# Will this change to a Trainium2 kernel pass its check?

The kernel runs 3 model parts in a row (granite350, mixerl, yuan) on the 8 cores of one Trainium2 chip. It is written with Tile and Bass and kept as a source tree under src/, which a build step joins into one file. The check builds it, runs it in the instruction-level simulator with the race detector on, and compares the outputs with a reference. The source before the change passes.

## The change

~~~diff
--- a/src/common/exchange.py
+++ b/src/common/exchange.py
@@ -22,7 +22,7 @@
             rank = core % 8
             if rank:
                 peer = get_cc_xor_peer_info(core, rank)
-                self.cc.remote_dma(out[:, rank, :], src, remote_sem=sem, pid=peer.peer_pid, routing_id=peer.peer_routing_id, dma_engine_mask=peer.peer_dma_mask)
+                self.cc.remote_dma(out[:, rank - 1, :], src, remote_sem=sem, pid=peer.peer_pid, routing_id=peer.peer_routing_id, dma_engine_mask=peer.peer_dma_mask)
             else:
                 masks = [get_cc_xor_peer_info(core + r, r).peer_dma_mask for r in range(1, 8)]
                 self.cc.wait_inc(sem, sum(bin(m).count("1") for m in masks), acquire=[out])
--- a/src/granite350/attention.py
+++ b/src/granite350/attention.py
@@ -18,34 +18,33 @@
         scores.unit(S, nc, k, 0, t)
     S.pe.wait(*st.ready[1][0])
     scores.rows(S, nc, k, 0)
-    nothing = [lambda: None]
+    nothing = lambda: None
     for kv in range(4):
-        units = [lambda t=t: scores.unit(S, nc, k, kv + 1, t) for t in scores.ORDER]
-        if kv == 0:
-            between = nothing + units + [lambda: (scores.rows(S, nc, k, 1), project(S, nc, k))]
-        elif kv == 1:
-            between = [lambda: turn(S, nc, k)] + units + [lambda: scores.rows(S, nc, k, 2)]
-        elif kv == 2:
-            between = units + nothing + [lambda: scores.rows(S, nc, k, 3)]
-        else:
-            between = nothing + [lambda: flip(S, nc, k, 0)] + 4 * nothing
+        u = [lambda t=t: scores.unit(S, nc, k, kv + 1, t) for t in scores.ORDER]
+        rows = lambda: scores.rows(S, nc, k, kv + 1)
+        between = [
+            [nothing, lambda: project(S, nc, k), u[0], u[1], lambda: (u[2](), u[3]()), rows],
+            [lambda: turn(S, nc, k), u[0], u[1], u[2], u[3], rows],
+            [u[0], u[1], u[2], u[3], rows, nothing],
+            [nothing, lambda: flip(S, nc, k, 0), nothing, nothing, nothing, nothing],
+        ][kv]
         probs.head(S, nc, k, kv, between)
     nc.scalar.preload_act_table(ACT.Silu)
     S.leave(S.pe, m.hT, k.stream.tiles["w_q1"], m.kall, m.kT, m.qT, m.mrow, m.vx, m.qr, m.mixN, c.ident, c.mask, c.maskT, c.zeros, *m.p)
-    S.leave(S.act, m.kT, m.qT, *m.p)
-    S.leave(S.dve, m.kT, m.qT, m.mrow, m.mixN, m.mixT, m.small, m.rope_a, m.rope_b, k.cos, k.sin)
-    S.leave(S.pool, m.qr, m.rope_a, m.rope_b)
+    S.leave(S.act, m.kT, m.qT, m.q2, m.small, *m.p)
+    S.leave(S.dve, m.kT, m.qT, m.mrow, m.mixN, m.mixT, m.small)
+    S.leave(S.pool, m.qr, m.q2, m.rope_a, m.rope_b, k.cos, k.sin)
 def project(S, nc, k):
     st = k.attn
-    S.pe.wait(S.dve, st.max_done[6])
-    st.rotated = query.second(S, nc, k, 1)
-    st.bank1 = S.dve.n
+    S.pe.wait(S.dve, st.max_done[3])
+    st.bank3, st.rotated = query.second(S, nc, k, 3)
+    st.ready[1].append(st.bank3)
 def turn(S, nc, k):
     st = k.attn
     S.pe.wait(S.dve, st.max_done[7])
     marks = keys.turn(S, nc, k, 1, 0)
     marks += [query.turn(S, nc, k, kv, kv, st.rotated) for kv in (2, 3)]
-    st.ready[2] = st.ready[3] = [*marks, (S.dve, st.bank1)]
+    st.ready[2] = st.ready[3] = marks
 def flip(S, nc, k, kp):
     m, c, st = k.g, k.consts, k.attn
     S.pe.wait(S.dve, st.max_done[15])
--- a/src/granite350/plan.py
+++ b/src/granite350/plan.py
@@ -32,8 +32,9 @@
         hid=[at("mixN", f"hid{i}", [128, 512], at=1024 * i) for i in range(2)],
         junk=at("qT", "junk", [128, 1024]),
         part=at("part", "part", [128, 1024]),
-        xr=ar.place("g_xr", [128, 1026], BF, RECV + 36352),
-        got=ar.place("g_got", [128, 1024], BF, RECV + 36352 + 2080),
+        q2=at("xo", "q2", [128, 512], F32),
+        xr=ar.place("g_xr", [128, 1026], BF, RECV + 36928),
+        got=ar.place("g_got", [128, 1024], BF, RECV + 36928 + 2080),
         kall=ar.place("g_kall", [128, 8, 256], BF, RECV),
         vall=ar.place("g_vall", [128, 8, 256], BF, RECV + 4096),
     )
--- a/src/granite350/query.py
+++ b/src/granite350/query.py
@@ -1,6 +1,6 @@
 from src.common import transpose, warm
 from src.common.matmul import accumulate
-from src.common.types import BF
+from src.common.types import ACT, ALU, BF
 from src.granite350 import rope
 def first(S, nc, k):
     m, ar = k.g, k.arena
@@ -14,9 +14,15 @@
     S.leave(S.dve, m.rope_a, m.rope_b, m.qr, m.qT, m.small, k.cos, k.sin, ar.pairs[0], ar.pairs[3])
     S.leave(S.act, m.qT, ar.pairs[3])
 def second(S, nc, k, bank):
-    S.dve.wait(S.pe, project(S, nc, k, 1, bank))
-    S.pool.wait(S.dve, S.dve.mark(products(nc, k, 1, bank)))
-    return S.pool, S.pool.mark(combine(nc.gpsimd, k, 1))
+    m = k.g
+    S.act.wait(S.pe, project(S, nc, k, 1, bank))
+    emptied = S.act.mark(nc.scalar.activation(m.q2[:], k.arena.bank(bank), ACT.Copy, scale=k.r1))
+    S.pool.wait(S.act, emptied)
+    q, half = m.q2[:].rearrange("p (h e) -> p h e", e=32), slice(512, 1024)
+    for out, table in ((m.rope_a, k.cos), (m.rope_b, k.sin)):
+        last = nc.gpsimd.tensor_tensor(out[:, half].rearrange("p (h e) -> p h e", e=32), q, table[:].unsqueeze(1).broadcast_to((128, 16, 32)), op=ALU.mult)
+    S.pool.settle(last)
+    return (S.act, emptied), (S.pool, S.pool.mark(combine(nc.gpsimd, k, 1)))
 def project(S, nc, k, n, bank):
     wq = k.stream.tiles[f"w_q{n}"]
     return accumulate(S, nc, k.arena.bank(bank), [(k.g.hT[:, i, :], wq[:, i, :]) for i in range(8)])
--- a/src/mixerl/channels.py
+++ b/src/mixerl/channels.py
@@ -1,18 +1,18 @@
 from src.common import norms, transpose
 from src.common.matmul import accumulate
-from src.common.types import ACT, BF
+from src.common.types import ACT, BF, F32
 from src.mixerl import config as C
 NORM_BANKS = (4, 5, 0)
 def norm(S, nc, k, tiles):
     m, c, ar = k.m, k.consts, k.arena
     stats = {j: m.small[:, 16 * j : 16 * j + 16] for j in tiles}
-    power = {}
     for j in tiles:
-        S.pool.wait(S.dve, norms.mean_var(S, nc, m.x2full[:, :, j, :], stats[j]))
-        power[j] = norms.rsqrt(S, nc, stats[j][:, 13:14], stats[j][:, 13:14], 1.0, C.EPS, c.half[:])
+        last = nc.vector.bn_aggr(stats[j][:, 12:14], m.x2full[:, :, 384 + 12 * j : 396 + 12 * j].bitcast(F32))
+    S.pool.wait(S.dve, S.dve.mark(last))
+    var = m.small[:, 16 * tiles[0] : 16 * tiles[-1] + 16].rearrange("p (j s) -> p j s", s=16)[:, :, 13]
+    S.dve.wait(S.pool, norms.rsqrt(S, nc, var, var, 1.0, C.EPS, c.half[:].broadcast_to((128, len(tiles)))))
     for j in tiles:
-        S.dve.wait(S.pool, power[j])
-        h = S.dve.mark(norms.apply(nc, m.hj[j][:].rearrange("p (c f) -> p c f", c=8), m.x2full[:, :, j, :], stats[j]))
+        h = S.dve.mark(norms.apply(nc, m.hj[j][:].rearrange("p (c f) -> p c f", c=8), m.x2full[:, :, 128 * j : 128 * j + 128], stats[j]))
         S.pe.wait(S.dve, h)
         out = ar.bank(NORM_BANKS[j]).bitcast(BF)
         cols = m.hj[j][:].rearrange("p (q i) -> p i q", i=8)
--- a/src/mixerl/plan.py
+++ b/src/mixerl/plan.py
@@ -11,7 +11,7 @@
         hj=[at("kT", f"hj{i}", [128, 1024], at=2048 * i) for i in range(3)],
         hT=at("qT", "hT", [128, 8, 384], wide=True),
         gc=at("vx", "gc", [128, 4, 384]),
-        x2b=at("vx", "x2b", [128, 3, 128], at=3072),
+        x2b=at("vx", "x2b", [128, 420], at=3072),
         part=[at("rope_a", "part0", [128, 8, 2, 128]), at("hT", "part1", [128, 8, 1, 128])],
         gt=at("mixT", "gt", [128, 4, 128]),
         x2=at("part", "x2", [128, 3, 128], F32),
@@ -20,16 +20,20 @@
         b_up=at("small2", "b_up", [128, 4], F32, 256),
         xt=recv(8192, "xt", [128, 3, 128]),
         ht=recv(8960, "ht", [128, 3, 128]),
-        x2full=recv(9728, "x2full", [128, 8, 3, 128]),
-        got=[recv(15872, "got0", [128, 8, 2, 128]), recv(19968, "got1", [128, 8, 1, 128])],
-        y1=[recv(22016, "y1a", [128, 8, 2, 128]), recv(26112, "y1b", [128, 8, 1, 128])],
+        x2full=recv(9728, "x2full", [128, 8, 420]),
+        got=[recv(16448, "got0", [128, 8, 2, 128]), recv(20544, "got1", [128, 8, 1, 128])],
+        y1=[recv(22592, "y1a", [128, 8, 2, 128]), recv(26688, "y1b", [128, 8, 1, 128])],
     )
-def loads(stream, w):
+def loads(stream, w, *names):
     tok = [
         (w["w_tu0"].rearrange("(k p) n -> p k n", p=128), lambda t: t[:, 0:1536].rearrange("p (k n) -> p k n", k=3)),
         (w["w_td0"].rearrange("(k p) n -> p k n", p=128), lambda t: t[:, 1536:3072].rearrange("p (k n) -> p k n", k=4)),
     ]
-    stream.add("m_tok", [128, 3072], tok)
-    stream.add("m_up", [128, 8, 512], [(w["w_c0up"].rearrange("(p k) n -> p k n", p=128), lambda t: t[:])])
-    stream.add("m_down", [128, 4, 1024], [(w["w_c0down"].rearrange("(k p) n -> p k n", p=128), lambda t: t[:])])
+    every = {
+        "m_tok": ([128, 3072], tok),
+        "m_up": ([128, 8, 512], [(w["w_c0up"].rearrange("(p k) n -> p k n", p=128), lambda t: t[:])]),
+        "m_down": ([128, 4, 1024], [(w["w_c0down"].rearrange("(k p) n -> p k n", p=128), lambda t: t[:])]),
+    }
+    for name in names:
+        stream.add(name, *every[name])
 
--- a/src/mixerl/tokens.py
+++ b/src/mixerl/tokens.py
@@ -1,4 +1,4 @@
-from src.common.types import ACT, ALU
+from src.common.types import ACT, ALU, F32
 def run(S, nc, k):
     m, ar = k.m, k.arena
     for vec, op in ((k.g_t, ALU.mult), (k.b_t, ALU.add)):
@@ -22,7 +22,10 @@
                 done.append(S.pe.mark(last))
     for j in range(3):
         S.dve.wait(S.pe, done[j])
-        last = nc.vector.scalar_tensor_tensor(m.x2b[:, j, :], ar.bank(4 + j)[:, 0:128], k.b_td[:, j : j + 1], m.xt[:, j, :], op0=ALU.add, op1=ALU.add)
+        last = nc.vector.scalar_tensor_tensor(m.x2b[:, 128 * j : 128 * j + 128], ar.bank(4 + j)[:, 0:128], k.b_td[:, j : j + 1], m.xt[:, j, :], op0=ALU.add, op1=ALU.add)
+    S.dve.settle(last)
+    for j in range(3):
+        last = nc.vector.bn_stats(m.x2b[:, 384 + 12 * j : 396 + 12 * j].bitcast(F32), m.x2b[:, 128 * j : 128 * j + 128])
     S.dve.mark(last)
     S.leave(S.dve, m.x2b)
     for j in range(3):
--- a/src/schedule.py
+++ b/src/schedule.py
@@ -7,7 +7,7 @@
 from src.common.section import Beats
 from src.common.stream import Stream
 from src.common import warm
-from src.common.types import BF
+from src.common.types import BF, I32
 from src.granite350 import attention, front, mixout, mlp, query
 from src.granite350 import config as granite_config
 from src.granite350 import plan as granite_plan
@@ -41,8 +41,10 @@
     k.stream = Stream(ar, tc)
     granite_plan.loads(k.stream, k.w)
     yuan_plan.loads_in(k.stream, yw, range(0, 2))
-    mixer_plan.loads(k.stream, mw)
-    yuan_plan.loads_in(k.stream, yw, range(2, 8))
+    mixer_plan.loads(k.stream, mw, "m_tok", "m_up")
+    yuan_plan.loads_in(k.stream, yw, range(2, 6))
+    mixer_plan.loads(k.stream, mw, "m_down")
+    yuan_plan.loads_in(k.stream, yw, range(6, 8))
     yuan_plan.loads_down(k.stream, yw)
     k.beats = Beats(tc)
     k.sems = {n: tc.alloc_semaphore(f"in_{n}") for n in ("x", "cos", "sin", "gains", "late", "rows", *k.rows)}
@@ -72,14 +74,14 @@
             mixout.run(S, nc, k)
             mlp.own(S, nc, k)
         ex.pair(g.xr[:], g.xo[:])
-        k.stream.batch("y_in3", behind=(g.xr,), sent=(g.xo,))
+        k.stream.batch("y_in4", behind=(g.xr,), sent=(g.xo,))
         with k.beats.section("granite_other") as S:
             mlp.carry(k)
             S.act.wait(S.dve, c.turn_rows(S, nc, k.arena.bank(3)))
             mlp.hidden(S, nc, k, 1, lambda: yuan_fold.run(S, nc, k, (0, 1)))
             mlp.down(S, nc, k, lambda: yuan_fold.run(S, nc, k, (2, 3)))
+        k.stream.batch("y_in5")
         ex.pair(g.got[:], g.part[:])
-        k.stream.batch("y_in7")
         with k.beats.section("granite_rest") as S:
             mlp.rest(S, nc, k)
         with k.beats.section("granite_output") as S:
@@ -95,8 +97,8 @@
         fold(k, 4, 5)
         with k.beats.section("mixer_tokens") as S:
             tokens.run(S, nc, k)
-        ex.send(m.x2full[:].rearrange("p c j f -> p c (j f)"), m.x2b[:].rearrange("p j f -> p (j f)"), repeat="R p f -> S p R f")
-        fold(k, 5, 7)
+        ex.send(m.x2full[:].bitcast(I32), m.x2b[:].bitcast(I32), repeat="R p f -> S p R f")
+        fold(k, 5, 6)
         waiting(k, 6, 60)
         k.stream.batch("y_down2", behind=(m.x2full,), sent=(m.x2b,))
         with k.beats.section("mixer_channels") as S:
@@ -104,7 +106,7 @@
         ex.send(flat(m.got[0]), flat(m.part[0], True), rearrange="R p (S f) -> S p R f")
         with k.beats.section("mixer_second_up") as S:
             channels.second_up(S, nc, k)
-        fold(k, 7, 8)
+        fold(k, 6, 8)
         waiting(k, 6, 40)
         with k.beats.section("mixer_output0") as S:
             output.run(S, nc, k, 0)
@@ -116,16 +118,17 @@
         with k.beats.section("yuan_hidden") as S:
             yuan_norm.turn(S, nc, k)
             hidden.run(S, nc, k)
+            hidden.down(S, nc, k, 0)
         ex.gather(y.y0[:], g.y0[:])
+        for t in range(2):
+            nc.sync.dma_start(out=y.res[:, t, :], in_=m.y1[0][:, bass.ds((k.pid_sp % 4) * 2, 2), t, :])
+        ex.send(y.got[0][:], y.part[0][:], rearrange="R p (S f) -> S p R f")
         with k.beats.section("mixer_output1") as S:
             output.run(S, nc, k, 1)
         ex.send(flat(m.y1[1]), m.y1o[1][:].rearrange("p j f -> p (j f)"), repeat="R p f -> S p R f")
-        for t in range(2):
-            nc.sync.dma_start(out=y.res[:, t, :], in_=m.y1[0][:, bass.ds((k.pid_sp % 4) * 2, 2), t, :])
-        for t in range(2):
-            with k.beats.section(f"yuan_down{t}") as S:
-                hidden.down(S, nc, k, t)
-            ex.send(y.got[t][:], y.part[t][:], rearrange="R p (S f) -> S p R f")
+        with k.beats.section("yuan_down1") as S:
+            hidden.down(S, nc, k, 1)
+        ex.send(y.got[1][:], y.part[1][:], rearrange="R p (S f) -> S p R f")
         for t in range(2):
             with k.beats.section(f"yuan_output{t}") as S:
                 yuan_output.run(S, nc, k, t)
@@ -150,12 +153,12 @@
     for j in range(8):
         rows = outs[0][128 * j : 128 * j + 128, :].rearrange("(c i) d -> i c d", c=8)
         nc.sync.dma_start(out=rows[:, 0, :], in_=g.y0[16 * j : 16 * j + 16, :])
-        nc.sync.dma_start(out=rows[:, 1:8, :], in_=y.y0[16 * j : 16 * j + 16, 1:8, :])
+        nc.sync.dma_start(out=rows[:, 1:8, :], in_=y.y0[16 * j : 16 * j + 16])
     for j in range(3):
         dst = outs[1][128 * j : 128 * j + 128, :].rearrange("p (c f) -> p c f", c=8)
         nc.sync.dma_start(out=dst, in_=m.y1[j // 2][:, :, j % 2, :])
     for t in range(2):
         dst = outs[2][128 * t : 128 * t + 128, :].rearrange("p (c f) -> p c f", c=8)
         nc.sync.dma_start(out=dst[:, 0, :], in_=y.out[t][:])
-        nc.sync.dma_start(out=dst[:, 1:8, :], in_=y.y2[t][:, 1:8, :])
+        nc.sync.dma_start(out=dst[:, 1:8, :], in_=y.y2[t][:])
 
--- a/src/yuan/hidden.py
+++ b/src/yuan/hidden.py
@@ -4,27 +4,32 @@
 from src.yuan import norm
 def run(S, nc, k):
     m, ar = k.y, k.arena
-    k.hid_done = []
+    k.hid_done, marks = [], []
     w = [k.stream.tiles[f"y_in{i}"] for i in range(8)]
     for mark in k.yT_ready:
         S.pe.wait(*mark)
+    def products(b):
+        a, n = C.HID[b]
+        if b >= 2:
+            S.pe.wait(S.dve, k.hid_done[b - 2])
+        outs = [ar.bank(2 * (b % 2) + q)[0:n, 0:256] for q in range(2)]
+        marks.append([accumulate(S, nc, out, [(w[i][:, q, a : a + n], m.yT[:, i, :]) for i in range(8)]) for q, out in enumerate(outs)])
+    products(0)
+    products(1)
+    norm.factors(S, nc, k)
+    S.dve.wait(S.act, k.rb_ready)
     for b, (a, n) in enumerate(C.HID):
         gate, up = (ar.bank(2 * (b % 2) + q)[0:n, 0:256] for q in range(2))
         tg, tu, sg = (x[b % 2][0:n, :] for x in (m.tg, m.tu, m.sg))
-        if b >= 2:
-            S.pe.wait(S.dve, k.hid_done[b - 2])
-        marks = [accumulate(S, nc, out, [(w[i][:, q, a : a + n], m.yT[:, i, :]) for i in range(8)]) for q, out in enumerate((gate, up))]
-        if b == 0:
-            norm.factors(S, nc, k)
-            S.dve.wait(S.act, k.rb_ready)
-        S.dve.wait(S.pe, marks[0])
-        g = S.dve.mark(nc.vector.tensor_tensor(tg, gate, m.rb[0:n, :], op=ALU.mult))
-        S.act.wait(S.dve, g)
+        S.dve.wait(S.pe, marks[b][0])
+        S.act.wait(S.dve, S.dve.mark(nc.vector.tensor_tensor(tg, gate, m.rb[0:n, :], op=ALU.mult)))
         s = S.act.mark(nc.scalar.activation(sg, tg, ACT.Silu))
-        S.dve.wait(S.pe, marks[1])
+        S.dve.wait(S.pe, marks[b][1])
         S.dve.settle(nc.vector.tensor_tensor(tu, up, m.rb[0:n, :], op=ALU.mult))
         S.dve.wait(S.act, s)
         k.hid_done.append(S.dve.mark(nc.vector.tensor_tensor(m.hid[0:n, b, :], tu, sg, op=ALU.mult)))
+        if b + 2 < len(C.HID):
+            products(b + 2)
     S.leave(S.pe, m.yT, *w, *ar.pairs[0:2])
     S.leave(S.act, *m.sg, *m.tg)
     S.leave(S.dve, m.rb, m.hid, *m.tg, *m.tu, *m.sg, *ar.pairs[0:2])
@@ -35,6 +40,8 @@
         pairs = []
         for b, (a, n) in enumerate(C.HID):
             w = k.stream.tiles[f"y_down{b // 2}"]
+            if t == 0:
+                S.pe.wait(S.dve, k.hid_done[b])
             pairs.append((m.hid[0:n, b, 128 * t : 128 * t + 128], w[0:n, b % 2, 512 * q : 512 * q + 512]))
         p = accumulate(S, nc, bank, pairs)
         line, copy = ((S.act, nc.scalar.copy), (S.dve, nc.vector.tensor_copy))[q % 2]
--- a/src/yuan/norm.py
+++ b/src/yuan/norm.py
@@ -1,5 +1,5 @@
 from src.common import norms, transpose
-from src.common.types import BF
+from src.common.types import ALU, BF
 from src.yuan import config as C
 def turn(S, nc, k):
     m, c, ar = k.y, k.consts, k.arena
@@ -13,9 +13,9 @@
         line, copy = ((S.act, nc.scalar.copy), (S.dve, nc.vector.tensor_copy))[h]
         line.wait(S.pe, p)
         k.yT_ready.append((line, line.mark(copy(m.yT[:, 4 * h : 4 * h + 4, :].rearrange("p i t -> p (i t)"), bank))))
-    for t in range(2):
-        ss = norms.square_sum(S, nc, m.junk[t][:].rearrange("p (c f) -> p c f", c=8), y1[:, :, t, :], m.small[:, t : t + 1])
-    S.pool.wait(S.act, ss)
+    rows = [(m.junk[t][:].rearrange("p (c f) -> p c f", c=8), y1[:, :, t, :], m.small[:, t : t + 1]) for t in range(2)]
+    S.pool.wait(S.act, norms.square_sum(S, nc, *rows[0]))
+    S.pool.wait(S.dve, S.dve.mark(nc.vector.tensor_tensor_reduce(rows[1][0], rows[1][1], rows[1][1], 1.0, 0.0, ALU.mult, ALU.add, rows[1][2])))
     k.r_ready = norms.rsqrt(S, nc, m.small[:, 2:4], m.small[:, 0:2], 1 / C.HALF, C.EPS, c.half[:].broadcast_to((128, 2)))
 def factors(S, nc, k):
     m, c, ar = k.y, k.consts, k.arena
@@ -29,7 +29,7 @@
     S.act.wait(S.pe, S.pe.mark(p))
     k.rb_ready = S.act.mark(nc.scalar.copy(m.rb[:], out))
     S.leave(S.pe, k.m.y1[0], m.rt, c.ident, c.ident32, *ar.pairs[2:4])
-    S.leave(S.act, k.m.y1[0], m.yT, *m.junk, m.small, m.rb, *ar.pairs[2:4])
-    S.leave(S.dve, m.yT, m.rt, m.small, ar.pairs[2])
+    S.leave(S.act, k.m.y1[0], m.yT, m.junk[0], m.small, m.rb, *ar.pairs[2:4])
+    S.leave(S.dve, k.m.y1[0], m.junk[1], m.yT, m.rt, m.small, ar.pairs[2])
     S.leave(S.pool, m.small, c.half)
 
--- a/src/yuan/plan.py
+++ b/src/yuan/plan.py
@@ -20,9 +20,9 @@
         res=at("hT", "res", [128, 2, 256]),
         out=[at("kr", "out0", [128, 256]), at("v", "out1", [128, 256])],
         small=at("small", "small", [128, 8], F32),
-        got=[recv(28160 + 4096 * i, f"got{i}", [128, 8, 256]) for i in range(2)],
-        y0=recv(36352, "y0all", [128, 8, 1024]),
-        y2=[recv(4096 * i, f"y2all{i}", [128, 8, 256]) for i in range(2)],
+        got=[recv(28736 + 4096 * i, f"got{i}", [128, 8, 256]) for i in range(2)],
+        y0=recv(36928, "y0all", [128, 7, 1024]),
+        y2=[recv(4096 * i, f"y2all{i}", [128, 7, 256]) for i in range(2)],
     )
 def loads_in(stream, w, blocks):
     for i in blocks:
~~~

## Review

The diff reorders stream loads and batches in src/schedule.py, moves exchanges and drops the y0 and y2 slot for the own core. In which order do sections, sends and batches stand in src/schedule.py from line 41, where the diff's loads hunk begins?

~~~text
$ cat -n src/schedule.py | sed -n '36,115p'
36	    k.rows = {"g_t": (k.g_t, mw["g_t0"]), "b_t": (k.b_t, mw["b_t0"]), "b_dn": (k.b_dn, mw["b_c0down"])}
37	    k.g_a, k.g_m = (c.gain(k.w[n], granite_plan.ORDER) for n in ("g_a", "g_m"))
38	    k.g_c, k.b_c = (c.gain(mw[n], "(p k) -> p k") for n in ("g_c0", "b_c0"))
39	    k.b_tu, k.b_td, k.b_up, k.g_y = (c.turned(v) for v in (mw["b_tu0"], mw["b_td0"], mw["b_c0up"], yw["g_m"]))
40	    k.ss1, k.r1, k.ss2, k.r2 = (k.g.small[:, i : i + 1] for i in range(4))
41	    k.stream = Stream(ar, tc)
42	    granite_plan.loads(k.stream, k.w)
43	    yuan_plan.loads_in(k.stream, yw, range(0, 2))
44	    mixer_plan.loads(k.stream, mw)
45	    yuan_plan.loads_in(k.stream, yw, range(2, 8))
46	    yuan_plan.loads_down(k.stream, yw)
47	    k.beats = Beats(tc)
48	    k.sems = {n: tc.alloc_semaphore(f"in_{n}") for n in ("x", "cos", "sin", "gains", "late", "rows", *k.rows)}
49	    return k
50	def run(tc, ins, outs):
51	    nc = tc.nc
52	    with ExitStack() as stack:
53	        k = setup(tc, ins, stack)
54	        g, m, y, c = k.g, k.m, k.y, k.consts
55	        buffers = [g.kall, g.vall, g.xr, g.got, m.xt, m.ht, m.x2full, *m.got, *m.y1, *y.got, y.y0, *y.y2]
56	        stack.enter_context(tc.manual_schedule())
57	        ex = Exchange(tc, stack, buffers, 16)
58	        gains = [(eng, c.gains[i], k.sems[n], list(c.gain_loads(2 * i, 2 * i + 2))) for i, (eng, n) in enumerate(((nc.scalar, "gains"), (nc.sync, "late")))]
59	        rows = (nc.sync, c.raw, k.sems["rows"], list(c.row_loads()))
60	        own = [(nc.sync, tile, k.sems[n], [(tile[:], src[:].unsqueeze(0).broadcast_to((128, 128)))]) for n, (tile, src) in k.rows.items()]
61	        cos, sin = (front.own_rows(k, n, t) for n, t in (("cos", k.cos), ("sin", k.sin)))
62	        k.stream.batch(gains[0], front.own_rows(k, "x", g.x), "wkv", cos, sin, "w_q0")
63	        with k.beats.section("granite_front") as S:
64	            front.run(S, nc, k)
65	        ex.send(g.kall[:], g.kr[:], repeat="R (j i) f -> S (R i) j f", sizes={"i": 16})
66	        ex.send(g.vall[:], g.v[:], repeat="R (j i) f -> S (R i) j f", sizes={"i": 16})
67	        with k.beats.section("granite_query") as S:
68	            query.first(S, nc, k)
69	        k.stream.batch("w_q1", "w_o1", gains[1], rows, *own, "y_in1", behind=(g.kall, g.vall), sent=(g.kr, g.v))
70	        with k.beats.section("granite_own") as S:
71	            attention.run(S, nc, k)
72	            mixout.run(S, nc, k)
73	            mlp.own(S, nc, k)
74	        ex.pair(g.xr[:], g.xo[:])
75	        k.stream.batch("y_in3", behind=(g.xr,), sent=(g.xo,))
76	        with k.beats.section("granite_other") as S:
77	            mlp.carry(k)
78	            S.act.wait(S.dve, c.turn_rows(S, nc, k.arena.bank(3)))
79	            mlp.hidden(S, nc, k, 1, lambda: yuan_fold.run(S, nc, k, (0, 1)))
80	            mlp.down(S, nc, k, lambda: yuan_fold.run(S, nc, k, (2, 3)))
81	        ex.pair(g.got[:], g.part[:])
82	        k.stream.batch("y_in7")
83	        with k.beats.section("granite_rest") as S:
84	            mlp.rest(S, nc, k)
85	        with k.beats.section("granite_output") as S:
86	            mlp.output(S, nc, k)
87	        early = slice(0, granite_config.EARLY)
88	        ex.send(m.xt[:], g.y0[early, :], rearrange="R (j i) (S f) -> S (R i) j f", sizes={"i": 16})
89	        with k.beats.section("mixer_hand") as S:
90	            hand.run(S, nc, k)
91	        ex.send(m.ht[:], m.hn[early, :], rearrange="R (j i) (S f) -> S (R i) j f", sizes={"i": 16})
92	        with k.beats.section("mixer_wait") as S:
93	            mixer_fold.run(S, nc, k)
94	            between(S, nc, k)
95	        fold(k, 4, 5)
96	        with k.beats.section("mixer_tokens") as S:
97	            tokens.run(S, nc, k)
98	        ex.send(m.x2full[:].rearrange("p c j f -> p c (j f)"), m.x2b[:].rearrange("p j f -> p (j f)"), repeat="R p f -> S p R f")
99	        fold(k, 5, 7)
100	        waiting(k, 6, 60)
101	        k.stream.batch("y_down2", behind=(m.x2full,), sent=(m.x2b,))
102	        with k.beats.section("mixer_channels") as S:
103	            channels.first(S, nc, k)
104	        ex.send(flat(m.got[0]), flat(m.part[0], True), rearrange="R p (S f) -> S p R f")
105	        with k.beats.section("mixer_second_up") as S:
106	            channels.second_up(S, nc, k)
107	        fold(k, 7, 8)
108	        waiting(k, 6, 40)
109	        with k.beats.section("mixer_output0") as S:
110	            output.run(S, nc, k, 0)
111	        ex.send(flat(m.y1[0]), m.y1o[0][:].rearrange("p j f -> p (j f)"), repeat="R p f -> S p R f")
112	        with k.beats.section("mixer_second_down") as S:
113	            channels.second_down(S, nc, k)
114	        ex.send(flat(m.got[1]), flat(m.part[1], True), rearrange="R p (S f) -> S p R f")
115	        waiting(k, 7, 24)
~~~

The read showed the order of sections and sends up to line 115: batch y_in3 stands at 75, y_in7 at 82 after the pair at 81, x2full's send at 98. The first hunk edits src/common/exchange.py. How do send, pair and gather use semaphores and waits?

~~~text
$ cat -n src/common/exchange.py | sed -n '1,80p'
1	from concourse import mybir
2	from concourse.replica_groups import get_cc_xor_peer_info
3	from src.common.types import ALL, I32
4	class Exchange:
5	    def __init__(self, tc, stack, buffers, count):
6	        self.tc, self.k = tc, 0
7	        self.cc = stack.enter_context(tc.collective(replica_groups=ALL, shared_outs=[b[:] for b in buffers], sems=count))
8	    def send(self, out, src, **pattern):
9	        sem = self._next()
10	        inc = self.cc.remote_dma_broadcast_einops(out, src, remote_sem=sem, **pattern)
11	        self.cc.wait_inc(sem, inc, acquire=[out])
12	    def pair(self, out, src):
13	        sem = self._next()
14	        for arm in self.tc.SwitchCoreId([mybir.EngineType.Pool], n=128):
15	            peer = get_cc_xor_peer_info(arm.logical % 128, 1)
16	            self.cc.remote_dma(out.bitcast(I32), src.bitcast(I32), remote_sem=sem, pid=peer.peer_pid, routing_id=peer.peer_routing_id, dma_engine_mask=peer.peer_dma_mask)
17	        self.cc.wait_inc(sem, bin(peer.peer_dma_mask).count("1"), acquire=[out])
18	    def gather(self, out, src):
19	        sem = self._next()
20	        for arm in self.tc.SwitchCoreId([mybir.EngineType.Pool], n=128):
21	            core = arm.logical % 128
22	            rank = core % 8
23	            if rank:
24	                peer = get_cc_xor_peer_info(core, rank)
25	                self.cc.remote_dma(out[:, rank, :], src, remote_sem=sem, pid=peer.peer_pid, routing_id=peer.peer_routing_id, dma_engine_mask=peer.peer_dma_mask)
26	            else:
27	                masks = [get_cc_xor_peer_info(core + r, r).peer_dma_mask for r in range(1, 8)]
28	                self.cc.wait_inc(sem, sum(bin(m).count("1") for m in masks), acquire=[out])
29	    def _next(self):
30	        self.k += 1
31	        return self.cc.sems[self.k - 1]
~~~

Exchange takes a fresh semaphore per call (29-31); gather writes out[:, rank, :] at 25 and puts its wait_inc in the rank 0 arm at 28, so slot rank - 1 covers slots 0 to 6. The diff reorders stream.add and stream.batch, built in schedule.py line 41 from src.common.stream. How does Stream allot slots, and what do batch, behind and sent mean?

~~~text
$ cat -n src/common/stream.py | sed -n '1,60p'
1	from src.common.arena import SLOT, SLOTS
2	from src.common.types import BF
3	RINGS = 16
4	class Stream:
5	    def __init__(self, arena, tc):
6	        self.tc, self.nc, self.arena, self.n, self.batches = tc, tc.nc, arena, 0, 0
7	        self.sems = [tc.alloc_semaphore(f"ring{i}") for i in range(RINGS)]
8	        self.plan, self.tiles = [], {}
9	    def add(self, name, shape, parts, slot=None):
10	        self.plan.append((name, shape, parts, len(self.plan) % SLOTS if slot is None else slot))
11	    def batch(self, *items, behind=(), sent=()):
12	        self.batches += 1
13	        done = {}
14	        with self.tc.tile_critical(name=f"stream{self.batches}", done=done):
15	            if behind:
16	                self.nc.sync.keepalive_nop([self.nc.sync.lower_ap(b[:]) for b in behind])
17	                self.nc.sync.clobber_nop([self.nc.sync.lower_ap(b[:]) for b in sent])
18	            for item in items:
19	                for eng, tile, sem, copies in self._upto(item) if isinstance(item, str) else [item]:
20	                    for out, src in copies:
21	                        eng.dma_start(out=out, in_=src).then_inc(sem, 16)
22	                    done.setdefault((sem, 16 * len(copies)), []).extend([tile[:], *(b[:] for b in (*behind, *sent))])
23	                    behind = sent = ()
24	    def _upto(self, last):
25	        name = None
26	        while name != last:
27	            name, shape, parts, slot = self.plan[self.n]
28	            tile = self.tiles[name] = self.arena.place(name, shape, BF, SLOT * slot)
29	            yield self.nc.sync, tile, self.sems[self.n % RINGS], [(part(tile), src) for src, part in parts]
30	            self.n += 1
~~~

Stream.add gives each entry slot len(plan) modulo SLOTS unless set (10), _upto places tiles in plan order on ring semaphore n modulo 16 (27-29), and line 1 takes SLOT and SLOTS from src.common.arena. What are SLOT, SLOTS, RECV and the bounds there, and how does place treat tiles that overlap?

~~~text
$ cat -n src/common/arena.py | sed -n '1,70p'
1	from src.common.types import F32, U8
2	SLOT, SLOTS = 8192, 13
3	RING, CONST, RECV, WORK = 0, 106496, 110592, 163328
4	END = 212832
5	CELLS = dict(
6	    x=2048, y0=2048, hT=2048, rope_a=4096, rope_b=4096, kr=512, v=512, qr=2048, vx=4160, kT=8192, qT=4096, p=4096,
7	    mixT=2048, mixN=2048, small=512, small2=512, xs=2080, xo=2080, part=2048,
8	)
9	class Arena:
10	    def __init__(self, nc, stack):
11	        self.nc = nc
12	        self.base = -(-nc.sbuf_base // 32) * 32
13	        stack.enter_context(nc.sbuf_tensor("arena", [128, END], U8))
14	        at, self.cells = WORK, {}
15	        for name, size in CELLS.items():
16	            self.cells[name] = (at, at + size)
17	            at += size
18	        assert at <= END, at
19	        self.pairs = [nc.alloc_psum_tensor(f"pair{i}", [128, 1024], F32) for i in range(4)]
20	    def place(self, name, shape, dtype, offset):
21	        return self.nc.alloc_sbuf_tensor_at(name, list(shape), dtype, offset=self.base + offset)
22	    def cell(self, cell, name, shape, dtype, at=0, wide=False):
23	        a, b = self.cells[cell]
24	        size = 4 if dtype == F32 else 2
25	        for d in shape[1:]:
26	            size *= d
27	        assert wide or a + at + size <= b, (name, at, size)
28	        return self.place(name, shape, dtype, a + at)
29	    def bank(self, i):
30	        return self.pairs[i // 2][:, 512 * (i % 2) : 512 * (i % 2) + 512]
31	class Region:
32	    def __init__(self, arena, start, end):
33	        self.arena, self.at, self.end = arena, start, end
34	    def __call__(self, name, shape, dtype, size):
35	        n = size
36	        for d in shape[1:]:
37	            n *= d
38	        t = self.arena.place(name, shape, dtype, self.at)
39	        self.at += -(-n // 32) * 32
40	        assert self.at <= self.end, (name, self.at, self.end)
41	        return t
~~~

The arena has 13 slots of 8192 bytes, RECV from 110592 to WORK at 163328 and no tracking in place; y0all at 36928 with 7 x 2048 bytes ends at 51264 of 52736. The diff places q2 on xo and moves xr in src/granite350/plan.py, whose loads schedule.py line 42 calls. Which granite weights take which slots, and what else lies on xo?

~~~text
$ cat -n src/granite350/plan.py | sed -n '1,66p'
1	from types import SimpleNamespace
2	from src.common.arena import RECV
3	from src.common.types import BF, F32
4	ORDER = "(h p k) -> p h k"
5	def tensors(ar):
6	    def at(cell, name, shape, dtype=BF, at=0):
7	        return ar.cell(cell, "g_" + name, shape, dtype, at)
8	    return SimpleNamespace(
9	        x=at("x", "x", [128, 1024]),
10	        y0=at("y0", "y0", [128, 1024]),
11	        hT=at("hT", "hT", [128, 8, 128]),
12	        rope_a=at("rope_a", "rope_a", [128, 1024], F32),
13	        rope_b=at("rope_b", "rope_b", [128, 1024], F32),
14	        kr=at("kr", "kr", [128, 256]),
15	        v=at("v", "v", [128, 256]),
16	        qr=at("qr", "qr", [128, 1024]),
17	        vx=at("vx", "vx", [128, 8, 4, 65]),
18	        kT=at("kT", "kT", [128, 4, 8, 128]),
19	        qT=at("qT", "qT", [128, 4, 8, 4, 16]),
20	        p=[at("p", f"p{i}", [128, 512], at=1024 * i) for i in range(4)],
21	        mixT=at("mixT", "mixT", [128, 2, 4, 128]),
22	        mixN=at("mixN", "mixN", [128, 2, 4, 2, 64]),
23	        small=at("small", "small", [128, 64], F32),
24	        mrow=at("small", "mrow", [128, 16], at=256),
25	        junk0=at("mixT", "junk0", [128, 1024]),
26	        x1=at("rope_a", "x1", [128, 1024], F32),
27	        hidT=at("rope_b", "hidT", [128, 4, 4, 128]),
28	        x1b=at("qr", "x1b", [128, 1024]),
29	        xs=at("xs", "xs", [128, 1024]),
30	        xo=at("xo", "xo", [128, 1026]),
31	        sg=[at("p", f"sg{i}", [128, 512], F32, 2048 * i) for i in range(2)],
32	        hid=[at("mixN", f"hid{i}", [128, 512], at=1024 * i) for i in range(2)],
33	        junk=at("qT", "junk", [128, 1024]),
34	        part=at("part", "part", [128, 1024]),
35	        xr=ar.place("g_xr", [128, 1026], BF, RECV + 36352),
36	        got=ar.place("g_got", [128, 1024], BF, RECV + 36352 + 2080),
37	        kall=ar.place("g_kall", [128, 8, 256], BF, RECV),
38	        vall=ar.place("g_vall", [128, 8, 256], BF, RECV + 4096),
39	    )
40	def tile(x, t):
41	    return x.rearrange("p (h c k) -> p h k c", h=2, k=4)[:, t // 4, t % 4, :]
42	def loads(stream, w):
43	    def rows(name, h, cols=slice(0, 1024)):
44	        return w[name].rearrange("(h p k) n -> p h k n", h=2, k=4)[:, h, :, cols]
45	    kv = []
46	    for q, n in enumerate(("w_k", "w_v")):
47	        kv.append((w[n].rearrange("(h p k) n -> p h (k n)", h=2, k=4), lambda t, q=q: t[:, q].rearrange("p (h k) n -> p h (k n)", h=2)))
48	    stream.add("wkv", [128, 2, 8, 256], kv)
49	    for n in range(2):
50	        parts = [(rows("w_q", h, slice(512 * n, 512 * n + 512)), lambda t, h=h: t[:, 4 * h : 4 * h + 4, :]) for h in range(2)]
51	        stream.add(f"w_q{n}", [128, 8, 512], parts)
52	    wo = w["w_o"].rearrange("(kp kv g e) n -> kp kv e g n", kp=2, kv=2, g=4)
53	    for kp in range(2):
54	        stream.add(f"w_o{kp}", [128, 4, 1024], [(wo[kp, kv], lambda t, kv=kv: t[64 * kv : 64 * kv + 64]) for kv in range(2)])
55	    for name in ("w_gate", "w_up"):
56	        for h in range(2):
57	            stream.add(f"{name}{h}", [128, 4, 1024], [(rows(name, h), lambda t: t[:])])
58	    down = w["w_down"].rearrange("(f p k) n -> f p k n", f=2, k=4)
59	    for f in range(2):
60	        stream.add(f"w_down{f}", [128, 4, 1024], [(down[f], lambda t: t[:])])
~~~

The loads (48-60) put wkv, w_q0, w_q1, w_o0, w_o1 in slots 0 to 4, gate, up and down in 5 to 10; by the diff y_in0 and y_in1 take 11 and 12, m_tok to y_in4 take 0 to 4, y_in5 takes w_gate0's slot 5. Where does src/granite350/mlp.py, called in schedule.py 73-86, leave those weights?

~~~text
$ cat -n src/granite350/mlp.py | sed -n '1,80p'
1	from src.common import transpose
2	from src.common.matmul import accumulate
3	from src.common.types import ACT, ALU, BF
4	from src.granite350 import config as C
5	from src.granite350.mixout import factors
6	def own(S, nc, k):
7	    m, ar = k.g, k.arena
8	    k.hid_ready, k.hidT_ready, k.flip_done, k.silu_done = {}, {}, {}, {}
9	    S.act.wait(S.pool, k.r2_ready)
10	    S.dve.wait(S.pool, k.r2_ready)
11	    hidden(S, nc, k, 0, ready=k.x1T_ready)
12	    S.leave(S.pe, m.xs, *[k.stream.tiles[f"{w}{h}"] for w in ("w_gate", "w_up") for h in range(2)], *ar.pairs)
13	    S.leave(S.dve, m.small, *m.hid, *m.sg, *ar.pairs)
14	    S.leave(S.act, m.small, *m.sg, *ar.pairs)
15	def carry(k):
16	    k.hid_ready = dict.fromkeys(k.hid_ready, 0)
17	    k.silu_done = dict.fromkeys(k.silu_done, 0)
18	def hidden(S, nc, k, b, fill=None, ready=(0, 0)):
19	    m = k.g
20	    rows, factor = ((m.xs, k.r2), (m.xr, factors(m.xr)))[b]
21	    for q, name in enumerate(("w_gate", "w_up")):
22	        marks = _products(S, nc, k, b, q, name, rows[:, 0:1024].rearrange("p (k t) -> p k t", k=8), ready)
23	        if b:
24	            S.leave(S.pe, *[k.stream.tiles[f"{name}{h}"] for h in range(2)])
25	        for n in range(2):
26	            (_silu, _product)[q](S, nc, k, 2 * b + n, marks[n], factor)
27	        if (b, q) == (1, 0):
28	            flip(S, nc, k, 0)
29	            flip(S, nc, k, 1)
30	            fill()
31	def _products(S, nc, k, b, q, name, rows, ready):
32	    marks = []
33	    for h in range(2):
34	        w = k.stream.tiles[f"{name}{h}"]
35	        S.pe.wait(S.dve, ready[h])
36	        for n in range(2):
37	            out = k.arena.bank(4 * b + 2 * q + n)
38	            marks.append(accumulate(S, nc, out, [(rows[:, 4 * h + i, :], w[:, i, 512 * n : 512 * n + 512]) for i in range(4)], first=h == 0, last=h == 1))
39	    return marks[2:]
40	def _silu(S, nc, k, f, mark, factor):
41	    m = k.g
42	    S.act.wait(S.pe, mark)
43	    S.act.wait(S.dve, k.hid_ready.get(f - 2, 0))
44	    bank = k.arena.bank(4 * (f // 2) + f % 2)
45	    k.silu_done[f] = S.act.mark(nc.scalar.activation(m.sg[f % 2][:], bank, ACT.Silu, scale=factor))
46	def _product(S, nc, k, f, mark, factor):
47	    m = k.g
48	    S.dve.wait(S.pe, mark)
49	    S.dve.wait(S.act, k.silu_done[f])
50	    S.dve.wait(S.pe, k.flip_done.get(f - 2, 0))
51	    bank = k.arena.bank(4 * (f // 2) + 2 + f % 2)
52	    k.hid_ready[f] = S.dve.mark(nc.vector.scalar_tensor_tensor(m.hid[f % 2][:], bank, factor, m.sg[f % 2][:], op0=ALU.mult, op1=ALU.mult))
53	def flip(S, nc, k, f):
54	    m, c = k.g, k.consts
55	    out = k.arena.bank(f).bitcast(BF)
56	    S.pe.wait(S.dve, k.hid_ready[f])
57	    S.pe.wait(S.act, k.silu_done[f])
58	    units = m.hid[f % 2][:].rearrange("p (c i) -> p i c", i=4)
59	    k.flip_done[f] = transpose.blocks(S, nc, c.ident, [out[:, 128 * i : 128 * i + 128] for i in range(4)], [units[:, i, :] for i in range(4)])
60	    line, copy = ((S.act, nc.scalar.copy), (S.dve, nc.vector.tensor_copy))[f % 2]
61	    line.wait(S.pe, k.flip_done[f])
62	    k.hidT_ready[f] = (line, line.mark(copy(m.hidT[:, f].rearrange("p k t -> p (k t)"), out[:, 0:512])))
63	def _down(S, nc, k, b, n):
64	    m = k.g
65	    for f in range(2):
66	        w = k.stream.tiles[f"w_down{f}"]
67	        S.pe.wait(*k.hidT_ready[2 * b + f])
68	        pairs = [(m.hidT[:, 2 * b + f, i, :], w[:, i, 512 * n : 512 * n + 512]) for i in range(4)]
69	        mark = accumulate(S, nc, k.arena.bank(4 + 2 * b + n), pairs, first=f == 0, last=f == 1)
70	    return mark
71	def down(S, nc, k, fill):
72	    m, ar = k.g, k.arena
73	    S.pe.wait(S.act, k.silu_done[3])
74	    own = _down(S, nc, k, 0, 0)
75	    flip(S, nc, k, 2)
76	    flip(S, nc, k, 3)
77	    fill()
78	    S.dve.wait(S.pe, own)
79	    S.dve.mark(nc.vector.scalar_tensor_tensor(m.x1[:, 0:512], ar.bank(4), C.RESIDUAL, m.x1[:, 0:512], op0=ALU.mult, op1=ALU.add))
80	    for n, line in enumerate((S.act, S.dve)):
~~~

The gate and up tiles are left by PE at line 24 within granite_other, so y_in5 in slot 5 stands behind that section. The diff's src/yuan/plan.py hunk touches got, y0 and y2 and is followed by loads_in. Which slots do the y_down tiles take, and which cells hold hid, part, res and junk?

~~~text
$ cat -n src/yuan/plan.py | sed -n '1,50p'
1	from types import SimpleNamespace
2	from src.common.arena import RECV
3	from src.common.types import BF, F32
4	from src.yuan import config as C
5	def tensors(ar):
6	    def at(cell, name, shape, dtype=BF, at=0):
7	        return ar.cell(cell, "y_" + name, shape, dtype, at)
8	    def recv(at, name, shape):
9	        return ar.place("y_" + name, shape, BF, RECV + at)
10	    return SimpleNamespace(
11	        yT=at("rope_b", "yT", [128, 8, 256]),
12	        rt=at("qr", "rt", [128, 2, 128], F32),
13	        rb=at("qr", "rb", [128, 256], F32, 1024),
14	        junk=[at("xs", "junk0", [128, 1024]), at("xo", "junk1", [128, 1024])],
15	        hid=at("vx", "hid", [128, 6, 256]),
16	        tg=[at("mixT", f"tg{i}", [128, 256], F32, 1024 * i) for i in range(2)],
17	        tu=[at("mixN", f"tu{i}", [128, 256], F32, 1024 * i) for i in range(2)],
18	        sg=[at("x", f"sg{i}", [128, 256], F32, 1024 * i) for i in range(2)],
19	        part=[at("kT", f"part{i}", [128, 2048], at=4096 * i) for i in range(2)],
20	        res=at("hT", "res", [128, 2, 256]),
21	        out=[at("kr", "out0", [128, 256]), at("v", "out1", [128, 256])],
22	        small=at("small", "small", [128, 8], F32),
23	        got=[recv(28160 + 4096 * i, f"got{i}", [128, 8, 256]) for i in range(2)],
24	        y0=recv(36352, "y0all", [128, 8, 1024]),
25	        y2=[recv(4096 * i, f"y2all{i}", [128, 8, 256]) for i in range(2)],
26	    )
27	def loads_in(stream, w, blocks):
28	    for i in blocks:
29	        parts = []
30	        for half in range(2):
31	            for q, name in enumerate(("w_gate", "w_up")):
32	                row = C.HALF * half + 128 * i
33	                parts.append((w[name][row : row + 128, :], lambda t, n=2 * half + q: t[:, n, :]))
34	        stream.add(f"y_in{i}", [128, 4, C.OWN], parts)
35	def loads_down(stream, w):
36	    for i in range(3):
37	        parts = []
38	        for q in range(2):
39	            a, n = C.HID[2 * i + q]
40	            parts.append((w["w_down"][a : a + n, :], lambda t, q=q, n=n: t[0:n, q, :]))
41	        stream.add(f"y_down{i}", [128, 2, C.DIM], parts, slot=0 if i == 2 else None)
~~~

The y_down2 tile is fixed to slot 0 (41), m_tok's slot before and after the reorder; y part0 lies on kT, res on hT, junk1 on xo, hid on vx. The attention hunk moves project to bank 3 behind max_done[3], with scores.unit and rows around it. Which banks do unit and rows in src/granite350/scores.py use, and what do they wait on?

~~~text
$ cat -n src/granite350/scores.py | sed -n '1,60p'
1	from src.common.types import ALU, AX
2	ORDER = (3, 2, 1, 0)
3	def unit(S, nc, k, kv, t):
4	    m, c, st = k.g, k.consts, k.attn
5	    u, turn = 4 * kv + t, 4 * kv + ORDER.index(t)
6	    pair, n = k.arena.pairs[turn % 2], 256 * (t + 1)
7	    S.pe.wait(S.dve, st.max_done.get(turn - 2, 0))
8	    for mark in st.ready[kv]:
9	        S.pe.wait(*mark)
10	    lhsT = m.qT[:, kv, 2 * t : 2 * t + 2].rearrange("p j g i -> p (j g i)")
11	    keys = m.kT[:, kv].rearrange("p b t -> p (b t)")
12	    for a in range(0, n, 512):
13	        b = min(a + 512, n)
14	        nc.tensor.matmul(pair[:, a:b], lhsT=lhsT, rhs=keys[:, a:b], start=True, stop=b < n)
15	    diag = pair[:, 256 * t : n]
16	    last = nc.tensor.matmul(diag, lhsT=c.ident[:], rhs=c.mask[:].rearrange("p b t -> p (b t)"), start=False, stop=True)
17	    S.dve.wait(S.pe, S.pe.mark(last))
18	    inst = nc.vector.tensor_reduce(m.mrow[:, u : u + 1], pair[:, 0:n], axis=AX.X, op=ALU.max, negate=True)
19	    st.max_done[turn] = S.dve.mark(inst)
20	def rows(S, nc, k, kv):
21	    m, c, st = k.g, k.consts, k.attn
22	    out = k.arena.bank(6 + kv % 2)[0:1, :]
23	    S.pe.wait(*st.bank_free.get(kv, (S.dve, 0)))
24	    S.pe.wait(S.dve, st.max_done[4 * kv + 3])
25	    for t in range(4):
26	        u = 4 * kv + t
27	        last = nc.tensor.matmul(out[:, 128 * t : 128 * t + 128], lhsT=m.mrow[:, u : u + 1], rhs=c.ident[:], start=True, stop=True)
28	    S.act.wait(S.pe, S.pe.mark(last))
29	    st.rows_done[kv] = S.act.mark(nc.scalar.copy(m.qT[64:65, kv].rearrange("p j g i -> p (j g i)"), out))
~~~

The unit lines put turns 0 and 2 on pair 0 and 1 and 3 on pair 1; bank 3 is read at turns 1 and 5, so max_done[3] and the new ready[1] mark guard it. The rows line 23 falls back to mark 0 if bank_free lacks kv, and the diff moves rows(3) one step up. Where does probs.head set bank_free and call between?

~~~text
$ cat -n src/granite350/probs.py | sed -n '1,60p'
1	from src.common.types import ACT, ALU
2	from src.granite350 import config as C
3	PACKS = ((0,), (1,), (2, 6), (3, 7), (4, 5))
4	def spans(pack):
5	    at = 0
6	    for b in pack:
7	        yield b, at, 4 - b // 2
8	        at += 128 * (4 - b // 2)
9	def head(S, nc, k, kv, between):
10	    st = k.attn
11	    S.pe.wait(S.act, st.rows_done[kv])
12	    for i, pack in enumerate(PACKS):
13	        between[i]()
14	        _scores(S, nc, k, kv, pack)
15	        if i:
16	            _values(S, nc, k, kv, i - 1)
17	    between[-1]()
18	    _values(S, nc, k, kv, len(PACKS) - 1)
19	    _normalize(S, nc, k, kv)
20	def _scores(S, nc, k, kv, pack):
21	    m, c, st = k.g, k.consts, k.attn
22	    q = st.packs
23	    bank = k.arena.bank(4 + q % 2)
24	    S.pe.wait(S.act, st.exp_done.get(q - 2, 0))
25	    for b, at, n in spans(pack):
26	        rhs = m.qT[:, kv, 2 * (b // 2) :].rearrange("p j g i -> p (j g i)")
27	        nc.tensor.matmul(bank[:, at : at + 128 * n], lhsT=m.kT[:, kv, b, :], rhs=rhs, start=True, stop=False)
28	        last = nc.tensor.matmul(bank[:, at : at + 128], lhsT=c.ident[:], rhs=c.maskT[:, b % 2, :], start=False, stop=True)
29	    S.act.wait(S.pe, S.pe.mark(last))
30	    S.act.wait(S.pe, st.values_done.get(q - 4, 0))
31	    st.exp_done[q] = S.act.mark(nc.scalar.activation(m.p[q % 4][:], bank, ACT.Exp, scale=C.SCORE_SCALE))
32	    st.packs += 1
33	def context(k, kv):
34	    return k.arena.bank(6 + kv % 2)[:, 0:260].rearrange("p (t e) -> p t e", t=4)
35	def _values(S, nc, k, kv, i):
36	    m, st = k.g, k.attn
37	    q = len(PACKS) * kv + i
38	    out = context(k, kv)
39	    S.pe.wait(S.pool, st.vx_ready)
40	    S.pe.wait(S.act, st.exp_done[q])
41	    for b, at, n in spans(PACKS[i]):
42	        for t in range(4 - n, 4):
43	            a = at + 128 * (t - 4 + n)
44	            first, end = b + t == 0, i == len(PACKS) - 1 and (b, t) == (5, 3)
45	            last = nc.tensor.matmul(out[:, t, :], lhsT=m.p[q % 4][:, a : a + 128], rhs=m.vx[:, b, kv, :], start=first, stop=end)
46	    st.values_done[q] = S.pe.mark(last)
47	def _normalize(S, nc, k, kv):
48	    m, st = k.g, k.attn
49	    out = context(k, kv)
50	    S.dve.wait(S.pe, st.values_done[len(PACKS) * kv + len(PACKS) - 1])
51	    inv = m.small[:, 48 + 4 * (kv % 2) : 52 + 4 * (kv % 2)]
52	    S.dve.settle(nc.vector.reciprocal(inv, out[:, :, 64]))
53	    mul = nc.vector.tensor_tensor(m.mixN[:, kv // 2, :, kv % 2, :], out[:, :, 0:64], inv.unsqueeze(2).broadcast_to((128, 4, 64)), op=ALU.mult)
54	    st.normed[kv] = S.dve.mark(mul)
55	    st.bank_free[kv + 2] = (S.dve, st.normed[kv])
~~~

Lines 12-19 and 55 show bank_free[3] set at the end of head 1, before head 2 calls rows(3); context banks 6 and 7 stay clear of bank 3. The diff appends to st.ready[1] and has Pool form rope_a and rope_b from q2 on xo. Is ready[1] its own list, and who touches xo?

~~~text
$ grep -rnE 'ready( ?=|\[)|rope_[ab]|\bxo\b|\br1\b|def (products|combine|turn)|max_done ?=|bank\(' src/granite350
src/granite350/query.py:10:    ready = (S.dve, S.dve.mark(combine(nc.vector, k, 0)))
src/granite350/query.py:14:    S.leave(S.dve, m.rope_a, m.rope_b, m.qr, m.qT, m.small, k.cos, k.sin, ar.pairs[0], ar.pairs[3])
src/granite350/query.py:22:    return accumulate(S, nc, k.arena.bank(bank), [(k.g.hT[:, i, :], wq[:, i, :]) for i in range(8)])
src/granite350/query.py:23:def products(nc, k, n, bank):
src/granite350/query.py:25:    return rope.products(nc, k, k.arena.bank(bank), k.g.rope_a[:, half], k.g.rope_b[:, half])
src/granite350/query.py:26:def combine(eng, k, n):
src/granite350/query.py:28:    return rope.combine(eng, k.g.qr[:, half], k.g.rope_a[:, half], k.g.rope_b[:, half])
src/granite350/query.py:29:def turn(S, nc, k, kv, bank, ready):
src/granite350/query.py:32:    bank = k.arena.bank(bank).bitcast(BF)
src/granite350/probs.py:23:    bank = k.arena.bank(4 + q % 2)
src/granite350/probs.py:34:    return k.arena.bank(6 + kv % 2)[:, 0:260].rearrange("p (t e) -> p t e", t=4)
src/granite350/mlp.py:11:    hidden(S, nc, k, 0, ready=k.x1T_ready)
src/granite350/mlp.py:16:    k.hid_ready = dict.fromkeys(k.hid_ready, 0)
src/granite350/mlp.py:18:def hidden(S, nc, k, b, fill=None, ready=(0, 0)):
src/granite350/mlp.py:35:        S.pe.wait(S.dve, ready[h])
src/granite350/mlp.py:37:            out = k.arena.bank(4 * b + 2 * q + n)
src/granite350/mlp.py:44:    bank = k.arena.bank(4 * (f // 2) + f % 2)
src/granite350/mlp.py:51:    bank = k.arena.bank(4 * (f // 2) + 2 + f % 2)
src/granite350/mlp.py:52:    k.hid_ready[f] = S.dve.mark(nc.vector.scalar_tensor_tensor(m.hid[f % 2][:], bank, factor, m.sg[f % 2][:], op0=ALU.mult, op1=ALU.mult))
src/granite350/mlp.py:55:    out = k.arena.bank(f).bitcast(BF)
src/granite350/mlp.py:56:    S.pe.wait(S.dve, k.hid_ready[f])
src/granite350/mlp.py:62:    k.hidT_ready[f] = (line, line.mark(copy(m.hidT[:, f].rearrange("p k t -> p (k t)"), out[:, 0:512])))
src/granite350/mlp.py:67:        S.pe.wait(*k.hidT_ready[2 * b + f])
src/granite350/mlp.py:69:        mark = accumulate(S, nc, k.arena.bank(4 + 2 * b + n), pairs, first=f == 0, last=f == 1)
src/granite350/mlp.py:79:    S.dve.mark(nc.vector.scalar_tensor_tensor(m.x1[:, 0:512], ar.bank(4), C.RESIDUAL, m.x1[:, 0:512], op0=ALU.mult, op1=ALU.add))
src/granite350/mlp.py:84:            S.act.mark(nc.scalar.activation(m.part[:, half], ar.bank(6 + n), ACT.Copy, scale=C.RESIDUAL))
src/granite350/mlp.py:86:            S.dve.mark(nc.vector.tensor_scalar(m.part[:, half], ar.bank(6 + n), C.RESIDUAL, None, op0=ALU.mult))
src/granite350/mlp.py:92:    k.hidT_ready = {f: (S.act, 0) for f in range(4)}
src/granite350/mlp.py:94:    S.dve.mark(nc.vector.scalar_tensor_tensor(m.x1[:, 512:1024], ar.bank(5), C.RESIDUAL, m.x1[:, 512:1024], op0=ALU.mult, op1=ALU.add))
src/granite350/front.py:23:    r1 = norms.rsqrt(S, nc, k.r1, k.ss1, 1 / C.DIM, C.EPS, c.half[:])
src/granite350/front.py:24:    S.pool.wait(S.pool, r1)
src/granite350/front.py:29:        out = ar.bank(h).bitcast(BF)
src/granite350/front.py:36:    c.turn_masks(S, nc, ar.bank(4), mask)
src/granite350/front.py:43:            t = accumulate(S, nc, ar.bank(2 + n)[:, 0:256], pairs, first=h == 0, last=h == 1)
src/granite350/front.py:46:    S.dve.wait(S.pool, r1)
src/granite350/front.py:47:    a, b = m.rope_a[:, 0:256], m.rope_b[:, 0:256]
src/granite350/front.py:48:    S.dve.settle(rope.products(nc, k, ar.bank(2)[:, 0:256], a, b))
src/granite350/front.py:51:    S.act.wait(S.pool, r1)
src/granite350/front.py:52:    S.act.mark(nc.scalar.activation(m.v[:], ar.bank(3)[:, 0:256], ACT.Copy, scale=k.r1))
src/granite350/front.py:54:    S.leave(S.dve, m.hT, m.kr, m.rope_a, m.rope_b, m.vx, m.qT, m.kT, m.small, c.cols, c.gains[0], c.mask, c.zeros, k.cos, k.sin, *ar.pairs[0:3])
(74 lines in all)
~~~

The grep, cut at 40 of 74 lines, showed ACT.Copy with scale=k.r1 already at front.py 52 but not ready[1], the body of rope.products or the use of xo, which stay open. The diff loads y.res and writes y.part[0] ahead of output.run(1), which feeds y1o[1]. On which cell does y1o lie, and how is st.ready built?

~~~text
$ grep -rnE 'y1o|st\.ready|ready ?= ?[\[{]|attn ?=|\.xo\b|\.res\b|tensor_tensor_reduce|at\("(kT|hT|xs|kr|v|xo)"|rope\.py|def down|y\.part|m\.part\[t\]' src
src/schedule.py:74:        ex.pair(g.xr[:], g.xo[:])
src/schedule.py:75:        k.stream.batch("y_in3", behind=(g.xr,), sent=(g.xo,))
src/schedule.py:111:        ex.send(flat(m.y1[0]), m.y1o[0][:].rearrange("p j f -> p (j f)"), repeat="R p f -> S p R f")
src/schedule.py:122:        ex.send(flat(m.y1[1]), m.y1o[1][:].rearrange("p j f -> p (j f)"), repeat="R p f -> S p R f")
src/schedule.py:124:            nc.sync.dma_start(out=y.res[:, t, :], in_=m.y1[0][:, bass.ds((k.pid_sp % 4) * 2, 2), t, :])
src/schedule.py:128:            ex.send(y.got[t][:], y.part[t][:], rearrange="R p (S f) -> S p R f")
src/granite350/mlp.py:71:def down(S, nc, k, fill):
src/granite350/mlp.py:92:    k.hidT_ready = {f: (S.act, 0) for f in range(4)}
src/granite350/mixout.py:30:    k.x1T_ready = []
src/granite350/mixout.py:44:    nc.gpsimd.tensor_copy(m.xo[:, 0:1024], m.xs[:])
src/granite350/mixout.py:46:    S.pool.mark(nc.gpsimd.tensor_copy(factors(m.xo), k.r2))
src/granite350/mixout.py:50:    S.leave(S.pool, m.xs, m.xo, m.small, c.half)
src/granite350/plan.py:11:        hT=at("hT", "hT", [128, 8, 128]),
src/granite350/plan.py:14:        kr=at("kr", "kr", [128, 256]),
src/granite350/plan.py:15:        v=at("v", "v", [128, 256]),
src/granite350/plan.py:18:        kT=at("kT", "kT", [128, 4, 8, 128]),
src/granite350/plan.py:29:        xs=at("xs", "xs", [128, 1024]),
src/granite350/plan.py:30:        xo=at("xo", "xo", [128, 1026]),
src/granite350/attention.py:8:        self.normed, self.bank_free, self.mix_ready = {}, {}, {}
src/granite350/attention.py:11:    k.attn = st = State()
src/granite350/attention.py:14:        st.ready[q] = [mark]
src/granite350/attention.py:19:    S.pe.wait(*st.ready[1][0])
src/granite350/attention.py:48:    st.ready[2] = st.ready[3] = [*marks, (S.dve, st.bank1)]
src/granite350/scores.py:8:    for mark in st.ready[kv]:
src/mixerl/output.py:4:    n = m.y1o[i].shape[1]
src/mixerl/output.py:8:    reduce.run(S, nc, c.ident, bank, parts, x2, m.y1o[i][:].rearrange("p j f -> p (j f)"))
src/mixerl/output.py:10:    S.leave(S.dve, m.x2, m.y1o[i], ar.pairs[3])
src/mixerl/plan.py:11:        hj=[at("kT", f"hj{i}", [128, 1024], at=2048 * i) for i in range(3)],
src/mixerl/plan.py:15:        part=[at("rope_a", "part0", [128, 8, 2, 128]), at("hT", "part1", [128, 8, 1, 128])],
src/mixerl/plan.py:18:        y1o=[at("kr", "y1o0", [128, 2, 128]), at("v", "y1o1", [128, 1, 128])],
src/mixerl/channels.py:35:def down(S, nc, k, group, part):
src/mixerl/channels.py:50:    k.hT_ready = {}
src/mixerl/channels.py:62:    k.hT_ready = {j: (S.act, 0) for j in C.GROUPS[1]}
src/yuan/norm.py:7:    k.yT_ready = []
src/yuan/output.py:5:    reduce.run(S, nc, c.ident, ar.bank(6 + t)[:, 0:256], parts, m.res[:, t, :], m.out[t][:])
src/yuan/output.py:7:    S.leave(S.dve, m.res, m.out[t], ar.pairs[3])
src/yuan/plan.py:14:        junk=[at("xs", "junk0", [128, 1024]), at("xo", "junk1", [128, 1024])],
src/yuan/plan.py:19:        part=[at("kT", f"part{i}", [128, 2048], at=4096 * i) for i in range(2)],
src/yuan/plan.py:20:        res=at("hT", "res", [128, 2, 256]),
src/yuan/plan.py:21:        out=[at("kr", "out0", [128, 256]), at("v", "out1", [128, 256])],
(44 lines in all)
~~~

attention.py 14 gives each ready[q] its own list; mixout.py 44 writes xo on Pool, the engine that reads q2; mixerl/plan.py 18 puts y1o on kr and v, clear of kT and hT. The diff loads m_down only with the y_down2 batch. Which lines take m_down, y_in or y_down from stream.tiles, and what shape has k.cos?

~~~text
$ grep -rnE 'm_down|stream\.tiles|cos ?[=,]|\bcos\[|table|S\.leave\(S\.pe, .*(hid|w_o|part)|ar\.bank\([^)]*q|sum_of|def square_sum' src
src/schedule.py:33:    k.cos, k.sin = region("cos", [128, 32], BF, 2), region("sin", [128, 32], BF, 2)
src/schedule.py:61:        cos, sin = (front.own_rows(k, n, t) for n, t in (("cos", k.cos), ("sin", k.sin)))
src/schedule.py:62:        k.stream.batch(gains[0], front.own_rows(k, "x", g.x), "wkv", cos, sin, "w_q0")
src/common/norms.py:2:def square_sum(S, nc, junk, src, out):
src/granite350/query.py:13:    S.leave(S.pe, m.hT, m.qr, k.consts.ident, k.consts.zeros, ar.pairs[0], ar.pairs[2], ar.pairs[3], k.stream.tiles["w_q0"])
src/granite350/query.py:14:    S.leave(S.dve, m.rope_a, m.rope_b, m.qr, m.qT, m.small, k.cos, k.sin, ar.pairs[0], ar.pairs[3])
src/granite350/query.py:21:    wq = k.stream.tiles[f"w_q{n}"]
src/granite350/mlp.py:12:    S.leave(S.pe, m.xs, *[k.stream.tiles[f"{w}{h}"] for w in ("w_gate", "w_up") for h in range(2)], *ar.pairs)
src/granite350/mlp.py:24:            S.leave(S.pe, *[k.stream.tiles[f"{name}{h}"] for h in range(2)])
src/granite350/mlp.py:34:        w = k.stream.tiles[f"{name}{h}"]
src/granite350/mlp.py:66:        w = k.stream.tiles[f"w_down{f}"]
src/granite350/mlp.py:87:    S.leave(S.pe, m.xr, m.hidT, *m.hid, k.consts.ident, *[k.stream.tiles[f"w_down{h}"] for h in range(2)], *ar.pairs)
src/granite350/mlp.py:95:    S.leave(S.pe, m.hidT, *[k.stream.tiles[f"w_down{h}"] for h in range(2)], ar.pairs[2])
src/granite350/front.py:37:    wkv = k.stream.tiles["wkv"]
src/granite350/front.py:54:    S.leave(S.dve, m.hT, m.kr, m.rope_a, m.rope_b, m.vx, m.qT, m.kT, m.small, c.cols, c.gains[0], c.mask, c.zeros, k.cos, k.sin, *ar.pairs[0:3])
src/granite350/rope.py:5:    for out, table in ((a, k.cos), (b, k.sin)):
src/granite350/rope.py:7:            out.rearrange("p (h e) -> p h e", e=32), v, k.r1, table[:].unsqueeze(1).broadcast_to((128, n, 32)), op0=ALU.mult, op1=ALU.mult
src/granite350/mixout.py:16:        wo = k.stream.tiles[f"w_o{kp}"]
src/granite350/mixout.py:20:    S.leave(S.pe, *[k.stream.tiles[f"w_o{n}"] for n in range(2)])
src/granite350/attention.py:33:    nc.scalar.preload_act_table(ACT.Silu)
src/granite350/attention.py:34:    S.leave(S.pe, m.hT, k.stream.tiles["w_q1"], m.kall, m.kT, m.qT, m.mrow, m.vx, m.qr, m.mixN, c.ident, c.mask, c.maskT, c.zeros, *m.p)
src/granite350/attention.py:36:    S.leave(S.dve, m.kT, m.qT, m.mrow, m.mixN, m.mixT, m.small, m.rope_a, m.rope_b, k.cos, k.sin)
src/mixerl/tokens.py:7:    w = k.stream.tiles["m_tok"]
src/mixerl/hand.py:7:    nc.scalar.preload_act_table(ACT.Gelu_apprx_tanh)
src/mixerl/plan.py:34:    stream.add("m_down", [128, 4, 1024], [(w["w_c0down"].rearrange("(k p) n -> p k n", p=128), lambda t: t[:])])
src/mixerl/channels.py:25:    w = k.stream.tiles["m_up"]
src/mixerl/channels.py:37:    w = k.stream.tiles["m_down"]
src/mixerl/channels.py:56:    S.leave(S.pe, m.hT, m.gc, c.ident, k.stream.tiles["m_up"], k.stream.tiles["m_down"], *ar.pairs, *m.hj)
src/mixerl/channels.py:64:    S.leave(S.pe, m.hT, m.gc, k.stream.tiles["m_up"], *ar.pairs[0:2])
src/mixerl/channels.py:66:    nc.scalar.preload_act_table(ACT.Silu)
src/mixerl/channels.py:71:    S.leave(S.pe, m.gc, k.stream.tiles["m_down"], ar.pairs[2])
src/mixerl/fold.py:4:    w = k.stream.tiles["m_up"]
src/yuan/fold.py:4:        w = k.stream.tiles[f"y_in{i}"]
src/yuan/hidden.py:8:    w = [k.stream.tiles[f"y_in{i}"] for i in range(8)]
src/yuan/hidden.py:37:            w = k.stream.tiles[f"y_down{b // 2}"]
src/yuan/hidden.py:44:    S.leave(S.pe, m.hid, *[k.stream.tiles[f"y_down{i}"] for i in range(3)], *pairs)
~~~

The grep showed m_down taken from stream.tiles at channels.py 37, 56 and 71, all behind the y_down2 batch by its place in schedule.py 101-113, and k.cos as [128, 32] (33), which fits the broadcast. Still open: the tensor_tensor_reduce semantics, rules of section entry and the banks of hidden.down. Does the changed kernel pass the check?

## Verdict

1. The change reorders weight loads, moves a query projection to bank 3 with q2 on xo, sends mixer statistics with x2full, drops one gather slot and advances yuan work.
2. Slots: m_tok to y_in4 take slots 0-4, freed by wkv to w_o1; y_in5 takes w_gate0's slot 5, left at mlp.py 24 in granite_other, which its batch follows. y_down2 stays in m_tok's slot 0. m_down is first used in channels.py, after its batch.
3. Bank 3: turns 1 and 5 of scores.unit read it; max_done[3] precedes the projection, and turn 5 waits for ready[1], its own list (attention.py 14), with the new ACT mark. rows(3) follows head 1, which sets bank_free[3].
4. q2: Pool reads it, waits for those reads at `S.pool.settle(last)` in query.second, and later writes xo (mixout.py 44); k.cos is [128, 32] as the broadcast needs.
5. Receive layout: x2full ends at 16448, y1b at 28736, y.got at 36928, y0 at 51264 of 52736.
6. res on hT and part0 on kT precede output1, whose y1o1 lies on v; part1's send stands ahead of the res load, but its release was not read. Likely safe.
7. Yuan hidden: the diff keeps hid_done waits before bank reuse and adds them for down(0).
8. Open and weighing most: tensor_tensor_reduce's semantics and section entry, unread; both likely hold.

Forecast: passes.

## The check

~~~text
tile_stack_granite350_mixerl_yuan.py: 37 modules, 1299 lines
Relative error of output 0 in the simulator: 1.540e-03
Relative error of output 1 in the simulator: 3.784e-03
Relative error of output 2 in the simulator: 4.885e-03
1 passed
~~~

## What the pass rests on

The run passed, with output errors from 1.540e-03 to 4.885e-03, so no hazard fired. The bank 3 mark in ready[1] is likely doubled, because probs.py line 40 makes PE wait for an exp that stands behind the q2 copy on ACT. Does src/yuan/hidden.py order its down products after the DVE writes of hid by anything other than the new wait?

~~~text
$ cat -n src/yuan/hidden.py | sed -n '1,56p'
1	from src.common.matmul import accumulate
2	from src.common.types import ACT, ALU
3	from src.yuan import config as C
4	from src.yuan import norm
5	def run(S, nc, k):
6	    m, ar = k.y, k.arena
7	    k.hid_done, marks = [], []
8	    w = [k.stream.tiles[f"y_in{i}"] for i in range(8)]
9	    for mark in k.yT_ready:
10	        S.pe.wait(*mark)
11	    def products(b):
12	        a, n = C.HID[b]
13	        if b >= 2:
14	            S.pe.wait(S.dve, k.hid_done[b - 2])
15	        outs = [ar.bank(2 * (b % 2) + q)[0:n, 0:256] for q in range(2)]
16	        marks.append([accumulate(S, nc, out, [(w[i][:, q, a : a + n], m.yT[:, i, :]) for i in range(8)]) for q, out in enumerate(outs)])
17	    products(0)
18	    products(1)
19	    norm.factors(S, nc, k)
20	    S.dve.wait(S.act, k.rb_ready)
21	    for b, (a, n) in enumerate(C.HID):
22	        gate, up = (ar.bank(2 * (b % 2) + q)[0:n, 0:256] for q in range(2))
23	        tg, tu, sg = (x[b % 2][0:n, :] for x in (m.tg, m.tu, m.sg))
24	        S.dve.wait(S.pe, marks[b][0])
25	        S.act.wait(S.dve, S.dve.mark(nc.vector.tensor_tensor(tg, gate, m.rb[0:n, :], op=ALU.mult)))
26	        s = S.act.mark(nc.scalar.activation(sg, tg, ACT.Silu))
27	        S.dve.wait(S.pe, marks[b][1])
28	        S.dve.settle(nc.vector.tensor_tensor(tu, up, m.rb[0:n, :], op=ALU.mult))
29	        S.dve.wait(S.act, s)
30	        k.hid_done.append(S.dve.mark(nc.vector.tensor_tensor(m.hid[0:n, b, :], tu, sg, op=ALU.mult)))
31	        if b + 2 < len(C.HID):
32	            products(b + 2)
33	    S.leave(S.pe, m.yT, *w, *ar.pairs[0:2])
34	    S.leave(S.act, *m.sg, *m.tg)
35	    S.leave(S.dve, m.rb, m.hid, *m.tg, *m.tu, *m.sg, *ar.pairs[0:2])
36	def down(S, nc, k, t):
37	    m, ar = k.y, k.arena
38	    for q in range(4):
39	        bank = ar.bank(4 * (1 - t) + q)
40	        pairs = []
41	        for b, (a, n) in enumerate(C.HID):
42	            w = k.stream.tiles[f"y_down{b // 2}"]
43	            if t == 0:
44	                S.pe.wait(S.dve, k.hid_done[b])
45	            pairs.append((m.hid[0:n, b, 128 * t : 128 * t + 128], w[0:n, b % 2, 512 * q : 512 * q + 512]))
46	        p = accumulate(S, nc, bank, pairs)
47	        line, copy = ((S.act, nc.scalar.copy), (S.dve, nc.vector.tensor_copy))[q % 2]
48	        line.wait(S.pe, p)
49	        line.mark(copy(m.part[t][:, 512 * q : 512 * q + 512], bank))
50	    pairs = ar.pairs[2:4] if t == 0 else ar.pairs[0:2]
51	    S.leave(S.pe, m.hid, *[k.stream.tiles[f"y_down{i}"] for i in range(3)], *pairs)
52	    S.leave(S.act, m.part[t], *pairs)
53	    S.leave(S.dve, m.part[t], *pairs)
~~~

The file answers in part: PE waits for hid_done[3] in products(5) by line 14, and for blocks 4 and 5 of hid these lines show no order on PE except lines 43-44. Without them, do the down products read hid ahead of DVE's writes at line 30?

The change puts hidden.down for t = 0 into the yuan_hidden section, so the section boundary no longer separates DVE's writes of hid (hidden.py 30) from PE's reads (45-46). Lines 43-44 replace it. Without them PE has waited for hid_done[3] at most, through products(5). PE should then read hid bytes on cell vx that DVE has not yet written, which still hold what the mixer's gc left there.

~~~diff
--- a/src/yuan/hidden.py
+++ b/src/yuan/hidden.py
@@ -40,8 +40,6 @@
         pairs = []
         for b, (a, n) in enumerate(C.HID):
             w = k.stream.tiles[f"y_down{b // 2}"]
-            if t == 0:
-                S.pe.wait(S.dve, k.hid_done[b])
             pairs.append((m.hid[0:n, b, 128 * t : 128 * t + 128], w[0:n, b % 2, 512 * q : 512 * q + 512]))
         p = accumulate(S, nc, bank, pairs)
         line, copy = ((S.act, nc.scalar.copy), (S.dve, nc.vector.tensor_copy))[q % 2]
~~~

The build should succeed; the run should stop at a down matmul on PE reading y_hid in block 4 or 5, with the text "potentially conflicting with" or "uninitialized", before any output is compared.

~~~text
tile_stack_granite350_mixerl_yuan.py: 37 modules, 1297 lines
E   concourse.bass_interp.WorkerRaceCondition: Worker process crashed during simulation: 1 (exit code 1), 2 (exit code 1), 3 (exit code 1), 4 (exit code 1), 5 (exit code 1), 6 (exit code 1), 7 (exit code 1), 8 (exit code 1)
E   Worker 1 raised bass_rust.RaceCondition: Single-core race (core 0)
E   READ(timed_kernel/y_hid_161) without proper synchronization with prior op WRITE(timed_kernel/y_hid_161) which is DVE instruction #131, but this READ is only synchronized with DVE instructions through #128.
E   Prior Instruction I-2157 : DVE TensorTensor wait:S[act0]>=27 out=[dt.bfloat16@timed_kernel/y_hid_161_set+1024:[[1536, 128], [1, 256]]] in=[dt.float32@timed_kernel/y_tu0_164_set:[[256, 128], [1, 256]], dt.float32@timed_kernel/y_sg0_166_set:[[256, 128], [1, 256]]] op=AluOpType.mult  update:S[dve0]++1 layer=timed_kernel
E   Current Instruction I-2171 :  PE Matmult wait:S[ring8]>=48 out=[dt.float32@pair2_set:[[1024, 128], [1, 512]]] in=[dt.bfloat16@timed_kernel/y_down2_1673_set:[[4096, 128], [1, 512]], dt.bfloat16@timed_kernel/y_hid_161_set+1024:[[1536, 128], [1, 128]]] start_tensor_calc=False stop_tensor_calc=False tile_size=(128, 128) tile_position=(0, 0)  layer=timed_kernel
E   Prior WRITE AP: PhysicalAccessPattern(ap=[[1536, 128], [1, 256]], offset=1024, dtype=dt.bfloat16, dynamic_ap_info=None, memref='timed_kernel/y_hid_161', memsetref='timed_kernel/y_hid_161_set', shape_register=None, bass_ap=None)
E   Current READ AP: PhysicalAccessPattern(ap=[[1536, 128], [1, 128]], offset=1024, dtype=dt.bfloat16, dynamic_ap_info=None, memref='timed_kernel/y_hid_161', memsetref='timed_kernel/y_hid_161_set', shape_register=None, bass_ap=None)
E   Shadow view of prior WRITE:1151
E   Shadow view of current READ:975
E   Prior Instruction Traceback:
E     File "test_sim_stack_granite350_mixerl_yuan.py", line 1161, in test_tile_stack_granite350_mixerl_yuan
E       _rtest()
E     File "test_sim_stack_granite350_mixerl_yuan.py", line 867, in test_tile_stack_granite350_mixerl_yuan
E       _ret = tile_stack_granite350_mixerl_yuan_kernel(tc, ins, outs)
E     File "src/main.py:11, in tile_stack_granite350_mixerl_yuan_kernel
E       schedule__run(tc, ins, outs)
E     File "src/schedule.py:120, in schedule__run
E       yuan_hidden__run(S, nc, k)
E     File "src/yuan/hidden.py:30, in yuan_hidden__run
E       k.hid_done.append(S.dve.mark(nc.vector.tensor_tensor(m.hid[0:n, b, :], tu, sg, op=common_types__ALU.mult)))
E   Current Instruction Traceback:
E     File "test_sim_stack_granite350_mixerl_yuan.py", line 1161, in test_tile_stack_granite350_mixerl_yuan
E       _rtest()
E     File "test_sim_stack_granite350_mixerl_yuan.py", line 867, in test_tile_stack_granite350_mixerl_yuan
E       _ret = tile_stack_granite350_mixerl_yuan_kernel(tc, ins, outs)
E     File "src/main.py:11, in tile_stack_granite350_mixerl_yuan_kernel
E       schedule__run(tc, ins, outs)
E     File "src/schedule.py:121, in schedule__run
E       yuan_hidden__down(S, nc, k, 0)
E     File "src/yuan/hidden.py:44, in yuan_hidden__down
E       p = common_matmul__accumulate(S, nc, bank, pairs)
E     File "src/common/matmul.py:4, in common_matmul__accumulate
E       inst = nc.tensor.matmul(out, lhsT=lhsT, rhs=rhs, start=first and i == 0, stop=last and i == n - 1)
E   caused by RuntimeError: in instruction I-2171: OpDebugInfo(OpDebugInfoData { op_name: None, tensorizer_id: None, filename: Some("tile_stack_granite350_mixerl_yuan.py"), lineno: Some(314), bass_funcname: Some("common_matmul__accumulate"), kernel_name: Some("test_tile_stack_granite350_mixerl_yuan:timed_kernel"), 
E   (The other workers' errors are in this exception's `raised`, and on stderr.)
1 failed
~~~

## Why

The change calls hidden.down for t = 0 inside the yuan_hidden section, so PE reads hid in the same section in which DVE writes it. Lines 43-44 of src/yuan/hidden.py make PE wait there for hid_done of every block. With these lines the kernel passed; with only them removed, worker 1 raised RaceCondition. The runs do not isolate the other edits, such as bank 3, q2 or the weight slots.

The forecast for the second run slipped in expecting the check on last-written bytes. The race detector fired instead: PE's read of hid block 4 was synchronized with DVE only through #128, while the write was #131.

With down(0) in yuan_hidden, the kernel held with the waits of lines 43-44 and raced without them, while the source before the change held without them, with down(0) in its own section, yuan_down0.

Read before the verdict: src/schedule.py:36-115, src/common/exchange.py:1-80, src/common/stream.py:1-60, src/common/arena.py:1-70, src/granite350/plan.py:1-66, src/granite350/mlp.py:1-80, src/yuan/plan.py:1-50, src/granite350/scores.py:1-60, src/granite350/probs.py:1-60.
